# Will this change to a Trainium2 kernel pass its check?

The kernel runs 4 model parts in a row (moonenc, mixerb, ret350, qwenmoe) on the 8 cores of one Trainium2 chip. It is written with Tile and Bass and kept as a source tree under src/, which a build step joins into one file. The check builds it, runs it in the instruction-level simulator with the race detector on, and compares the outputs with a reference. The source before the change passes.

## The change

~~~diff
--- a/src/mixerb/plan.py
+++ b/src/mixerb/plan.py
@@ -5,7 +5,7 @@
 from src.common.tokens import BLOCKS, ROWS, every_row
 from src.mixerb.config import C_HID, CC, HC, KC, PER_CORE, T_HID, TC, TOKENS, WIDTH
 STAGES = ["mx.norm", "mx.tok", "mx.cnorm", "mx.chan"]
-TOKEN, SMALL = "m0.out", "m1.attn"
+TOKEN, SMALL = "m1.attn", "m1.attn"
 UP = (("m1.attn", 0, 4), ("m1.out", 4, 6))
 DOWN = (("m1.out", 0, 12), ("mx.tok", 12, 16), ("mx.cnorm", 16, 24))
 def bufs():
@@ -19,9 +19,9 @@
         Buf("mx.hch", (128, BLOCKS, PER_CORE), BF16, "m1.attn", "mx.tok"),
         Buf("mx.wtu", (128, BLOCKS, T_HID), BF16, TOKEN, "mx.tok"),
         Buf("mx.wtd", (128, TC, TOKENS), BF16, TOKEN, "mx.norm"),
-        Buf("mx.wtdp", (128, TC, 8, ROWS), BF16, "m1.qkv", "mx.tok"),
-        Buf("mx.btd16", (ROWS, 1), BF16, "m1.qkv", "m1.qkv"),
-        Buf("mx.btd", (ROWS, 1), F32, "m1.qkv", "mx.cnorm"),
+        Buf("mx.wtdp", (128, TC, 8, ROWS), BF16, "m1.out", "mx.tok"),
+        Buf("mx.btd16", (ROWS, 1), BF16, "m1.qkv", "m1.out"),
+        Buf("mx.btd", (ROWS, 1), F32, "m1.out", "mx.cnorm"),
         Buf("mx.thidT", (128, TC, PER_CORE), BF16, "mx.tok", "mx.tok"),
         Buf("mx.tm", (ROWS, 8, PER_CORE), BF16, "mx.tok", "mx.cnorm"),
         Buf("mx.tmall", (ROWS, 8, PER_CORE), BF16, "m1.attn", "mx.cnorm"),
--- a/src/moonenc/plan.py
+++ b/src/moonenc/plan.py
@@ -17,7 +17,7 @@
     ]
     for i in range(LAYERS):
         p, meet = f"m{i}.", ("setup", "m0.attn")[i]
-        start, late = ("setup", "m0.attn")[i], ("m0.attn", "m0.out")[i]
+        start, late = ("setup", "m0.out")[i], ("m0.attn", "m0.out")[i]
         out += [
             Buf(p + "wqkv", (KP, 3, KC, WIDTH), BF16, start, p + "qkv"),
             Buf(p + "wo", (KP, KC, WIDTH), BF16, start, p + "out"),
@@ -53,7 +53,7 @@
     tables = [Load("m." + n, (slice(None), m), every_row(ins["moonenc_" + n], m)) for n in ("cos", "sin") for m in range(BLOCKS)]
     out = []
     for i in range(LAYERS):
-        p, s, late = f"m{i}.", ("setup", "m0.attn")[i], ("m0.attn", "m0.out")[i]
+        p, s, late = f"m{i}.", ("setup", "m0.out")[i], ("m0.attn", "m0.out")[i]
         qkv = [Load(p + "wqkv", (slice(None), j), rows(g(n, i))) for j, n in ((1, "w_k"), (2, "w_v"), (0, "w_q"))]
         out += [
             Group(s, [Load(p + "ga", whole, gain(g("g_a", i)))] + qkv),
--- a/src/moonenc/qkv.py
+++ b/src/moonenc/qkv.py
@@ -14,5 +14,4 @@
     k.exchange.scatter(k.buf(p + "all")[:].rearrange("p m j e -> p m (j e)"), qkv[:].rearrange("t h j e -> t (h j e)"), "R (m a) (S f) -> S (R a) m f", a=BLOCK)
     if i == 0:
         nc.vector.tensor_copy(k.buf("m.x")[:], k.buf("m.x16")[:])
-    k.warm(18, 5)
 
--- a/src/ret350/plan.py
+++ b/src/ret350/plan.py
@@ -12,8 +12,7 @@
     "ret350_w_g": (None, HALF_SHARD),
     "ret350_log_decay": (HEAD_SHARD,),
 }
-SMALL, QKV, UP, DOWN = "m0.out", "mx.cnorm", "rt.norm", "rt.norm"
-OUT = (("mx.cnorm", 0, 10), ("mx.cnorm", 10, 16))
+SMALL, QKV, OUT, UP, DOWN = "m0.out", "mx.cnorm", "mx.cnorm", "rt.norm", "rt.norm"
 SHORT = 1024
 def bufs():
     return [
@@ -46,7 +45,7 @@
         Buf("rt.z", (ROWS, CORES, HALF), BF16, "rt.out", "rt.out"),
         Buf("rt.diag", (ROWS, HEADS, ROWS), BF16, "rt.out", "rt.out"),
         Buf("rt.yT", (128, OC, ROWS), BF16, "rt.out", "rt.out"),
-        Buf("rt.wo", (128, OC, WIDTH), BF16, OUT[0][0], "rt.out"),
+        Buf("rt.wo", (128, OC, WIDTH), BF16, OUT, "rt.out"),
         Buf("rt.xT", (128, KC, ROWS), F32, "rt.out", "rt.mlp"),
         Buf("rt.sq2", (128, KC, ROWS), BF16, "rt.mlp", "rt.mlp"),
         Buf("rt.xg", (128, KC, ROWS), F32, "rt.mlp", "rt.mlp"),
@@ -65,7 +64,7 @@
     return [
         Group(SMALL, [Load("rt.decay16", whole, g("log_decay").partition_broadcast(128))] + tables),
         Group(QKV, [Load("rt.raw", cols(a, n), rows(g(name))) for name, a, n in shards]),
-        *(Group(stage, chunks("rt.wo", rows(g("w_o")), slice(a, b), SHORT)) for stage, a, b in OUT),
+        Group(OUT, chunks("rt.wo", rows(g("w_o")), piece=SHORT)),
         Group(UP, chunks("rt.wup", rows(g("w_up")), piece=SHORT)),
         *following[:-1],
         Group(DOWN, chunks("rt.wdown", rows(g("w_down")), piece=SHORT)),
--- a/src/schedule.py
+++ b/src/schedule.py
@@ -37,7 +37,7 @@
         mixer_start.load_rows(k)
         vectors.make(k, 5)
         ret_start.tables(k)
-        mixer_start.reorder(k)
+        k.warm(14, 5)
     def ret_fold():
         for _ in fold(k, k.buf("rt.w"), k.buf("rt.raw"), vectors.columns(k, "ret350_g_a"), 6, 2, [k.buf("rt.fold")[:]]):
             pass
@@ -55,10 +55,11 @@
     for i in range(2):
         for s, f in (("qkv", qkv.emit), ("attn", attention.emit), ("out", out_proj.emit), ("mlp", mlp.emit)):
             out[f"m{i}.{s}"] = [lambda f=f, i=i: f(k, i)]
-    out["m0.qkv"] += [lambda: moon_start.tables(k), lambda: ret_start.gaps(k), lambda: consts.make_late(k)]
+    out["m0.qkv"] += [lambda: k.warm(18, 5), lambda: moon_start.tables(k), lambda: ret_start.gaps(k), lambda: consts.make_late(k)]
     out["m0.attn"] += [lambda: meet("m1.all", "m1.mix")]
     out["m1.qkv"] += [late_setup]
     out["m1.attn"] += [lambda: ret_start.fade(k), lambda: meet("mx.hch", "mx.tmall", also=[every[0]])]
+    out["m1.out"] += [lambda: mixer_start.reorder(k)]
     out["mx.norm"] = [lambda: norm.emit(k)]
     out["mx.tok"] = [lambda: token_mix.emit(k), lambda: send(0), lambda: meet("rt.hT", "rt.sgall", "rt.statsall", "rt.mixall", also=[every[1]])]
     out["mx.cnorm"] = [lambda: channel_norm.emit(k)]
@@ -68,9 +69,9 @@
     out["rt.core"] = [lambda: retention.emit(k), lambda: send(1), lambda: meet("qw.hT", "qw.xcols", "qw.mixall", "qw.yall", also=[every[2]], more=1)]
     out["rt.out"] = [lambda: gate.emit(k), lambda: ret_out.emit(k)]
     out["rt.mlp"] = [ret_mlp_and_fold]
-    out["qw.norm"] = [lambda: qwen_norm.emit(k)]
+    out["qw.norm"] = [lambda: store(0, 0, 5), lambda: store(1, 0, 5), lambda: qwen_norm.emit(k)]
     out["qw.qkv"] = [lambda: hand_over.tokens_first(k, k.buf("y2")[:], k.buf("y2T")[:], 3, nc.scalar.copy), lambda: qwen_qkv.emit(k), lambda: qwen_norm.residual(k), lambda: send(2)]
-    out["qw.attn"] = [lambda: store(0, 0, 5), lambda: store(1, 0, 5), lambda: store(2, 128, 4), lambda: qwen_attention.emit(k)]
+    out["qw.attn"] = [lambda: store(2, 128, 4), lambda: qwen_attention.emit(k)]
     out["qw.out"] = [lambda: qwen_out.emit(k), lambda: qwen_out.store(k)]
     return out
 def run(tc, stack, ins, outs):
~~~

## Review

The change moves buffer lifetimes, load stages, a reorder and two stores between stages, and moves the warm-up calls out of qkv.emit into src/schedule.py, still in m0.qkv and m1.qkv, the one in m1.qkv now as k.warm(14, 5). The question for src/schedule.py is in what order the stages run, and where mixer_start.reorder and the two store calls stand now.

~~~text
$ cat -n src/schedule.py | sed -n '1,80p'
1	from src.common import consts, hand_over, rank0, vectors
2	from src.common.arena import Arena, Buf
3	from src.common.base import BF16, CORES, ENGINE
4	from src.common.fold import fold
5	from src.common.kernel import LOG_EXP, Kernel
6	from src.common.stream import Group, Stream
7	from src.mixerb import channel_mlp, channel_norm, norm, plan as mixer_plan, start as mixer_start, token_mix
8	from src.moonenc import attention, mlp, out_proj, plan as moon_plan, qkv, start as moon_start
9	from src.qwenmoe import attention as qwen_attention, norm as qwen_norm, out_proj as qwen_out, plan as qwen_plan, qkv as qwen_qkv, start as qwen_start
10	from src.ret350 import gate, mlp as ret_mlp, norm as ret_norm, out_proj as ret_out, plan as ret_plan, qkvg, retention, start as ret_start
11	STAGES = ["setup", *moon_plan.STAGES, *mixer_plan.STAGES, *ret_plan.STAGES, *qwen_plan.STAGES, "end"]
12	SHARDS = ret_plan.SHARDS | qwen_plan.SHARDS
13	ORDERED = {ENGINE.PE, ENGINE.Activation, ENGINE.DVE, ENGINE.Pool, ENGINE.SP}
14	def all_bufs():
15	    hand = [
16	        Buf("y0", (80, 416), BF16, "mx.norm", "qw.attn"),
17	        Buf("y1T", (128, 6, 80), BF16, "mx.chan", "rt.out"),
18	        Buf("y1", (80, 768), BF16, "rt.qkvg", "qw.attn"),
19	        Buf("y2T", (128, 8, 64), BF16, "rt.mlp", "qw.qkv"),
20	        Buf("y2", (64, 1024), BF16, "qw.qkv", "qw.out"),
21	    ]
22	    shared = consts.bufs("setup", "end") + vectors.bufs("m0.attn", "qw.attn") + hand
23	    return shared + moon_plan.bufs() + mixer_plan.bufs() + ret_plan.bufs() + qwen_plan.bufs()
24	def steps(k, ins, outs):
25	    nc = k.nc
26	    every = [nc.dram_tensor(f"y{i}all", [CORES, rows, n], BF16)[:, :, :] for i, (rows, n) in enumerate(((80, 416), (80, 768), (64, 1024)))]
27	    meet = lambda *names, also=(), more=0: k.exchange.meet([*(k.buf(n)[:] for n in names), *also], len(names) + len(also) + more)
28	    send = lambda i: rank0.send(k, every[i], k.buf(f"y{i}")[:], every[i])
29	    store = lambda i, first, blocks: rank0.store_rows(k, outs[i], every[i], k.buf(f"y{i}")[:], first, blocks)
30	    def setup():
31	        k.table(LOG_EXP)
32	        moon_start.load_rows(k)
33	        consts.make(k)
34	        meet("m0.all", "m0.mix")
35	        moon_start.pads(k)
36	    def late_setup():
37	        mixer_start.load_rows(k)
38	        vectors.make(k, 5)
39	        ret_start.tables(k)
40	        mixer_start.reorder(k)
41	    def ret_fold():
42	        for _ in fold(k, k.buf("rt.w"), k.buf("rt.raw"), vectors.columns(k, "ret350_g_a"), 6, 2, [k.buf("rt.fold")[:]]):
43	            pass
44	    def qwen_fold():
45	        work = [k.buf("qw.fold")[:, i] for i in range(2)]
46	        for _ in fold(k, k.buf("qw.w"), k.buf("qw.raw"), vectors.columns(k, "qwenmoe_g_a"), 8, 8, work):
47	            pass
48	    def ret_mlp_and_fold():
49	        ps = ret_mlp.emit(k)
50	        qwen_start.mask(k)
51	        qwen_fold()
52	        ret_mlp.finish(k, ps)
53	        qwen_start.tables(k)
54	    out = {"setup": [setup]}
55	    for i in range(2):
56	        for s, f in (("qkv", qkv.emit), ("attn", attention.emit), ("out", out_proj.emit), ("mlp", mlp.emit)):
57	            out[f"m{i}.{s}"] = [lambda f=f, i=i: f(k, i)]
58	    out["m0.qkv"] += [lambda: moon_start.tables(k), lambda: ret_start.gaps(k), lambda: consts.make_late(k)]
59	    out["m0.attn"] += [lambda: meet("m1.all", "m1.mix")]
60	    out["m1.qkv"] += [late_setup]
61	    out["m1.attn"] += [lambda: ret_start.fade(k), lambda: meet("mx.hch", "mx.tmall", also=[every[0]])]
62	    out["mx.norm"] = [lambda: norm.emit(k)]
63	    out["mx.tok"] = [lambda: token_mix.emit(k), lambda: send(0), lambda: meet("rt.hT", "rt.sgall", "rt.statsall", "rt.mixall", also=[every[1]])]
64	    out["mx.cnorm"] = [lambda: channel_norm.emit(k)]
65	    out["mx.chan"] = [lambda: channel_mlp.emit(k)]
66	    out["rt.norm"] = [lambda: ret_norm.emit(k), ret_fold]
67	    out["rt.qkvg"] = [lambda: qkvg.emit(k), lambda: hand_over.tokens_first(k, k.buf("y1")[:], k.buf("y1T")[:], 6, nc.scalar.copy)]
68	    out["rt.core"] = [lambda: retention.emit(k), lambda: send(1), lambda: meet("qw.hT", "qw.xcols", "qw.mixall", "qw.yall", also=[every[2]], more=1)]
69	    out["rt.out"] = [lambda: gate.emit(k), lambda: ret_out.emit(k)]
70	    out["rt.mlp"] = [ret_mlp_and_fold]
71	    out["qw.norm"] = [lambda: qwen_norm.emit(k)]
72	    out["qw.qkv"] = [lambda: hand_over.tokens_first(k, k.buf("y2")[:], k.buf("y2T")[:], 3, nc.scalar.copy), lambda: qwen_qkv.emit(k), lambda: qwen_norm.residual(k), lambda: send(2)]
73	    out["qw.attn"] = [lambda: store(0, 0, 5), lambda: store(1, 0, 5), lambda: store(2, 128, 4), lambda: qwen_attention.emit(k)]
74	    out["qw.out"] = [lambda: qwen_out.emit(k), lambda: qwen_out.store(k)]
75	    return out
76	def run(tc, stack, ins, outs):
77	    arena = Arena(tc, stack, all_bufs(), STAGES)
78	    groups = moon_plan.groups(ins) + [Group("m0.attn", vectors.loads(ins))] + mixer_plan.groups(ins) + ret_plan.groups(ins, qwen_plan.groups(ins))
79	    k = Kernel(tc, ins, outs, arena, Stream(tc, arena, groups))
80	    todo = steps(k, ins, outs)
~~~

The question for src/common/arena.py is how a Buf with a first and a last stage is given an offset, and whether stage order alone decides which buffers may share bytes.

~~~text
$ cat -n src/common/arena.py | sed -n '1,56p'
1	from dataclasses import dataclass
2	from src.common.base import PSUM, nbytes
3	SBUF_BYTES = 205 * 1024
4	BANK_BYTES = 2048
5	BANKS = 8
6	ALIGN = 64
7	@dataclass(frozen=True)
8	class Buf:
9	    name: str
10	    shape: tuple
11	    dtype: object
12	    first: str
13	    last: str
14	    @property
15	    def size(self):
16	        n = nbytes(self.dtype)
17	        for d in self.shape[1:]:
18	            n *= d
19	        return -(-n // ALIGN) * ALIGN
20	def solve(bufs, stages):
21	    at = {s: i for i, s in enumerate(stages)}
22	    placed, offsets = [], {}
23	    for b in sorted(bufs, key=lambda b: (-b.size, at[b.first])):
24	        assert b.name not in offsets and at[b.first] <= at[b.last], b
25	        taken = sorted((o, o + p.size) for o, p in placed if at[p.first] <= at[b.last] and at[b.first] <= at[p.last])
26	        offset = 0
27	        for low, high in taken:
28	            if offset + b.size <= low:
29	                break
30	            offset = max(offset, high)
31	        placed.append((offset, b))
32	        offsets[b.name] = offset
33	    return offsets, max(o + p.size for o, p in placed)
34	class Arena:
35	    def __init__(self, tc, stack, bufs, stages):
36	        self.bufs = {b.name: b for b in bufs}
37	        self.stages = stages
38	        self.offsets, self.used = solve(bufs, stages)
39	        assert self.used <= SBUF_BYTES, f"the plan needs {self.used} of {SBUF_BYTES} bytes"
40	        self.sbuf = stack.enter_context(tc.tile_pool(name="arena", bufs=1))
41	        self.psum = stack.enter_context(tc.tile_pool(name="banks", bufs=1, space=PSUM))
42	        self.stage = stages[0]
43	        self.live, self.count = {}, 0
44	    def enter(self, stage):
45	        self.stage = stage
46	    def get(self, name):
47	        b, at = self.bufs[name], self.stages.index
48	        assert at(b.first) <= at(self.stage) <= at(b.last), f"{name} used in {self.stage}, planned {b.first}..{b.last}"
49	        if name not in self.live:
50	            tag = name.replace(".", "_")
51	            self.live[name] = self.sbuf.tile(list(b.shape), b.dtype, name=tag, tag=tag, offset=self.offsets[name])
52	        return self.live[name]
53	    def bank(self, first, shape, dtype):
54	        self.count += 1
55	        tag = f"bank{first}_{self.count}"
56	        return self.psum.tile(list(shape), dtype, name=tag, tag=tag, offset=first * BANK_BYTES)
~~~

The question for src/common/stream.py is on which queue and at which stage a Group of loads is issued, and what its transfers wait for.

~~~text
$ cat -n src/common/stream.py | sed -n '1,54p'
1	from dataclasses import dataclass
2	from concourse import mybir
3	from src.common.base import nbytes
4	RING = 6
5	PIECE = 4096
6	DMA_INC = 16
7	@dataclass(frozen=True)
8	class Load:
9	    buf: str
10	    index: tuple
11	    src: object
12	    piece: int = PIECE
13	def pieces(dst, src, size):
14	    if len(dst.shape) < 3:
15	        return [(dst, src)]
16	    _, c, n = src.shape
17	    row = n * nbytes(src.dtype)
18	    if row > size:
19	        k = next(i for i in range(2, n) if n % i == 0 and row // i <= size)
20	        parts = [(slice(i, i + 1), slice(n // k * j, n // k * (j + 1))) for i in range(c) for j in range(k)]
21	    else:
22	        k = size // row
23	        parts = [(slice(i, min(i + k, c)), slice(0, n)) for i in range(0, c, k)]
24	    return [(dst[:, a, b], src[:, a, b]) for a, b in parts]
25	def chunks(buf, src, part=slice(None), piece=PIECE):
26	    return [Load(buf, (slice(None), part), src[:, part], piece)]
27	@dataclass(frozen=True)
28	class Group:
29	    stage: str
30	    loads: list
31	class Stream:
32	    def __init__(self, tc, arena, groups):
33	        self.tc, self.nc, self.arena = tc, tc.nc, arena
34	        self.groups = list(groups)
35	        self.ring = [tc.alloc_semaphore(f"stream{i}") for i in range(RING)]
36	        self.turn, self.held_by = 0, None
37	    def gate(self, ins):
38	        self.held_by = ins
39	    def pump(self, stage):
40	        for g in self.groups:
41	            if g.stage == stage:
42	                self.start(g.loads)
43	    def start(self, loads):
44	        sem = self.ring[self.turn % RING]
45	        self.turn += 1
46	        names = list(dict.fromkeys(x.buf for x in loads))
47	        todo = [piece for x in loads for piece in pieces(self.arena.get(x.buf)[x.index], x.src, x.piece)]
48	        with self.tc.tile_critical(name="load_" + names[0].replace(".", "_"), done={(sem, DMA_INC * len(todo)): [self.arena.get(n)[:] for n in names]}) as section:
49	            for dst, src in todo:
50	                self.nc.sync.dma_start(out=dst, in_=src).then_inc(sem, DMA_INC)
51	        if self.held_by is not None:
52	            info = mybir.DependencyInfo(mybir.DependencyClass.Sync, mybir.DependencyReason.DATA)
53	            self.tc.add_manual_dep(section, self.held_by.ins.name, info, reason="weights wait for the exchange")
54	            self.held_by = None
~~~

The question for src/mixerb/plan.py is which loads use TOKEN, which use SMALL, and what sizes and stages the mixer buffers have before the change.

~~~text
$ cat -n src/mixerb/plan.py | sed -n '1,55p'
1	from src.common.arena import Buf
2	from src.common.base import BF16, F32
3	from src.common.norms import SCRATCH
4	from src.common.stream import Group, Load, chunks
5	from src.common.tokens import BLOCKS, ROWS, every_row
6	from src.mixerb.config import C_HID, CC, HC, KC, PER_CORE, T_HID, TC, TOKENS, WIDTH
7	STAGES = ["mx.norm", "mx.tok", "mx.cnorm", "mx.chan"]
8	TOKEN, SMALL = "m0.out", "m1.attn"
9	UP = (("m1.attn", 0, 4), ("m1.out", 4, 6))
10	DOWN = (("m1.out", 0, 12), ("mx.tok", 12, 16), ("mx.cnorm", 16, 24))
11	def bufs():
12	    return [
13	        Buf("mx.x", (ROWS, WIDTH), F32, "mx.norm", "mx.cnorm"),
14	        Buf("mx.gt", (ROWS, WIDTH), BF16, SMALL, "mx.norm"),
15	        Buf("mx.bt", (ROWS, WIDTH), BF16, SMALL, "mx.norm"),
16	        Buf("mx.h", (ROWS, WIDTH), F32, "mx.norm", "mx.norm"),
17	        Buf("mx.h16", (ROWS, WIDTH), BF16, "mx.norm", "mx.tok"),
18	        Buf("mx.scratch", (ROWS, SCRATCH), F32, "mx.norm", "mx.cnorm"),
19	        Buf("mx.hch", (128, BLOCKS, PER_CORE), BF16, "m1.attn", "mx.tok"),
20	        Buf("mx.wtu", (128, BLOCKS, T_HID), BF16, TOKEN, "mx.tok"),
21	        Buf("mx.wtd", (128, TC, TOKENS), BF16, TOKEN, "mx.norm"),
22	        Buf("mx.wtdp", (128, TC, 8, ROWS), BF16, "m1.qkv", "mx.tok"),
23	        Buf("mx.btd16", (ROWS, 1), BF16, "m1.qkv", "m1.qkv"),
24	        Buf("mx.btd", (ROWS, 1), F32, "m1.qkv", "mx.cnorm"),
25	        Buf("mx.thidT", (128, TC, PER_CORE), BF16, "mx.tok", "mx.tok"),
26	        Buf("mx.tm", (ROWS, 8, PER_CORE), BF16, "mx.tok", "mx.cnorm"),
27	        Buf("mx.tmall", (ROWS, 8, PER_CORE), BF16, "m1.attn", "mx.cnorm"),
28	        Buf("mx.gc", (128, KC), BF16, SMALL, "mx.cnorm"),
29	        Buf("mx.bc", (128, KC), BF16, SMALL, "mx.cnorm"),
30	        Buf("mx.hn", (ROWS, WIDTH), BF16, "mx.cnorm", "mx.cnorm"),
31	        Buf("mx.hT", (128, KC, ROWS), BF16, "mx.cnorm", "mx.chan"),
32	        Buf("mx.xT", (128, CC, ROWS), F32, "mx.cnorm", "mx.chan"),
33	        Buf("mx.wup", (128, KC, C_HID), BF16, UP[0][0], "mx.chan"),
34	        Buf("mx.wdown", (128, HC, WIDTH), BF16, DOWN[0][0], "mx.chan"),
35	        Buf("mx.wide", (128, 2, 512 // ROWS, ROWS), F32, "mx.chan", "mx.chan"),
36	        Buf("mx.hidT", (128, HC, ROWS), BF16, "mx.chan", "mx.chan"),
37	    ]
38	def groups(ins):
39	    g = lambda name: ins["mixerb_" + name]
40	    whole = (slice(None),)
41	    cols = lambda v: v.rearrange("(p c) -> p c", c=KC)
42	    up, down = g("w_c0up").rearrange("(p c) n -> p c n", c=KC), g("w_c0down").rearrange("(c p) n -> p c n", p=128)
43	    small = [
44	        Load("mx.gt", whole, g("g_t0").partition_broadcast(ROWS)),
45	        Load("mx.bt", whole, g("b_t0").partition_broadcast(ROWS)),
46	        Load("mx.gc", whole, cols(g("g_c0"))),
47	        Load("mx.bc", whole, cols(g("b_c0"))),
48	    ]
49	    return [
50	        Group(TOKEN, [Load("mx.wtd", whole, g("w_td0").rearrange("(c p) n -> p c n", p=128))]),
51	        Group(TOKEN, [Load("mx.wtu", (slice(None), m), every_row(g("w_tu0"), m)) for m in range(BLOCKS)]),
52	        Group(SMALL, small),
53	        *(Group(stage, [Load("mx.wup", (slice(None), slice(a, b)), up[:, a:b])]) for stage, a, b in UP),
54	        *(Group(stage, chunks("mx.wdown", down, slice(a, b))) for stage, a, b in DOWN),
55	    ]
~~~

The lines showed that run() ends after line 80 of src/schedule.py, that solve shares bytes strictly by stage intervals, and that Stream.start pumps on nc.sync with a ring of 6 semaphores. The question is how run() walks the stages at the end of the file.

~~~text
$ cat -n src/schedule.py | sed -n '76,88p'
76	def run(tc, stack, ins, outs):
77	    arena = Arena(tc, stack, all_bufs(), STAGES)
78	    groups = moon_plan.groups(ins) + [Group("m0.attn", vectors.loads(ins))] + mixer_plan.groups(ins) + ret_plan.groups(ins, qwen_plan.groups(ins))
79	    k = Kernel(tc, ins, outs, arena, Stream(tc, arena, groups))
80	    todo = steps(k, ins, outs)
81	    stack.enter_context(tc.manual_schedule(engines=ORDERED))
82	    for stage in STAGES:
83	        arena.enter(stage)
84	        with tc.nc.named_scope(stage):
85	            for step in todo.get(stage, ()):
86	                step()
87	            k.stream.pump(stage)
88	    k.exchange.leave()
~~~

src/schedule.py line 87 pumps a stage's loads after its steps, so mx.wtd would now be loaded after m1.attn's steps, before reorder in m1.out. src/mixerb/plan.py showed mx.wtd and mx.wtu are loaded at TOKEN, and the change moves that to m1.attn. The question is what mixer_start.load_rows and reorder read and write, and on which engines.

~~~text
$ cat -n src/mixerb/start.py | sed -n '1,12p'
1	from src.common.base import CORES
2	from src.common.tokens import PLACES, block_rows, own_rows
3	def load_rows(k):
4	    for rows, part in own_rows(k.ins["mixerb_b_td0"].unsqueeze(1), k.nc.scalar.partition_id()):
5	        k.nc.scalar.dma_start(out=k.buf("mx.btd16")[rows], in_=part)
6	def reorder(k):
7	    nc = k.nc
8	    nc.gpsimd.tensor_copy(k.buf("mx.btd")[:], k.buf("mx.btd16")[:])
9	    src, dst = k.buf("mx.wtd"), k.buf("mx.wtdp")
10	    for m, (token, count, step, first) in enumerate(PLACES):
11	        part = src[:, :, token : token + CORES * count].rearrange("p c (r a h) -> h p c r a", r=CORES, h=step)[first]
12	        nc.gpsimd.tensor_copy(dst[:, :, :, block_rows(m)], part)
~~~

src/mixerb/start.py showed reorder reading mx.wtd and mx.btd16. src/common/arena.py showed that bytes are shared by stage interval alone, with one tile per name. The question is which stages and sizes the moonenc buffers have, and which loads use start and late.

~~~text
$ cat -n src/moonenc/plan.py | sed -n '1,65p'
1	from src.common.arena import Buf
2	from src.common.base import BF16, F32
3	from src.common.norms import SCRATCH
4	from src.common.stream import Group, Load
5	from src.common.tokens import BLOCKS, ROWS, every_row
6	from src.moonenc.config import HC, HEAD, HEADS, HIDDEN, KC, KP, LAYERS, PAD, TOKENS, TURNED, VPAD, WIDTH
7	PARTS = ("qkv", "attn", "out", "mlp")
8	STAGES = [f"m{i}.{s}" for i in range(LAYERS) for s in PARTS]
9	def bufs():
10	    out = [
11	        Buf("m.x", (ROWS, WIDTH), F32, "setup", "mx.norm"),
12	        Buf("m.x16", (ROWS, WIDTH), BF16, "setup", "m0.qkv"),
13	        Buf("m.cos", (128, BLOCKS, TURNED // 2), BF16, "setup", "m0.qkv"),
14	        Buf("m.sin", (128, BLOCKS, TURNED // 2), BF16, "setup", "m0.qkv"),
15	        Buf("m.cos2", (128, BLOCKS, TURNED), BF16, "setup", "m1.attn"),
16	        Buf("m.sin2", (128, BLOCKS, TURNED), BF16, "setup", "m1.attn"),
17	    ]
18	    for i in range(LAYERS):
19	        p, meet = f"m{i}.", ("setup", "m0.attn")[i]
20	        start, late = ("setup", "m0.attn")[i], ("m0.attn", "m0.out")[i]
21	        out += [
22	            Buf(p + "wqkv", (KP, 3, KC, WIDTH), BF16, start, p + "qkv"),
23	            Buf(p + "wo", (KP, KC, WIDTH), BF16, start, p + "out"),
24	            Buf(p + "wup", (KP + 1, KC, HIDDEN), BF16, late, p + "mlp"),
25	            Buf(p + "wdown", (128, HC, WIDTH), BF16, late, p + "mlp"),
26	            Buf(p + "bdown", (ROWS, WIDTH), BF16, late, p + "mlp"),
27	            Buf(p + "ga", (KP, KC), BF16, start, p + "qkv"),
28	            Buf(p + "gm", (KP, KC), BF16, start, p + "mlp"),
29	            Buf(p + "scratch", (ROWS, SCRATCH), F32, start, p + "mlp"),
30	            Buf(p + "hn", (ROWS, WIDTH), BF16, p + "qkv", p + "mlp"),
31	            Buf(p + "hT", (KP + 1, KC, ROWS), BF16, "setup", p + "mlp"),
32	            Buf(p + "qkv", (ROWS, HEADS, 3, HEAD), BF16, p + "qkv", p + "attn"),
33	            Buf(p + "all", (128, BLOCKS, 3, HEAD), BF16, meet, p + "attn"),
34	            Buf(p + "work", (128, 2, BLOCKS, 2, TURNED), F32, p + "attn", p + "attn"),
35	            Buf(p + "qk", (128, BLOCKS, 2, PAD), BF16, "setup", p + "attn"),
36	            Buf(p + "v", (128, BLOCKS, VPAD), BF16, "setup", p + "attn"),
37	            Buf(p + "kT", (128, TOKENS), BF16, p + "attn", p + "attn"),
38	            Buf(p + "qT", (128, TOKENS), BF16, p + "attn", p + "attn"),
39	            Buf(p + "qmT", (128, TOKENS), BF16, p + "attn", p + "attn"),
40	            Buf(p + "pT", (128, BLOCKS, BLOCKS * 128), BF16, p + "attn", p + "attn"),
41	            Buf(p + "sum", (128, BLOCKS), F32, p + "attn", p + "attn"),
42	            Buf(p + "mine", (128, BLOCKS, HEAD), BF16, p + "attn", p + "out"),
43	            Buf(p + "mix", (ROWS, HEADS, HEAD), BF16, meet, p + "out"),
44	            Buf(p + "mixT", (KP, KC, ROWS), BF16, p + "out", p + "out"),
45	            Buf(p + "hidT", (128, HC, ROWS), BF16, p + "mlp", p + "mlp"),
46	        ]
47	    return out
48	def groups(ins):
49	    g = lambda name, i: ins["moonenc_" + name][i]
50	    rows = lambda w: w.rearrange("(p c) n -> p c n", c=KC)
51	    gain = lambda v: v.rearrange("(p c) -> p c", c=KC)
52	    whole = (slice(None),)
53	    tables = [Load("m." + n, (slice(None), m), every_row(ins["moonenc_" + n], m)) for n in ("cos", "sin") for m in range(BLOCKS)]
54	    out = []
55	    for i in range(LAYERS):
56	        p, s, late = f"m{i}.", ("setup", "m0.attn")[i], ("m0.attn", "m0.out")[i]
57	        qkv = [Load(p + "wqkv", (slice(None), j), rows(g(n, i))) for j, n in ((1, "w_k"), (2, "w_v"), (0, "w_q"))]
58	        out += [
59	            Group(s, [Load(p + "ga", whole, gain(g("g_a", i)))] + qkv),
60	            *([Group(s, tables)] if i == 0 else []),
61	            Group(s, [Load(p + "wo", whole, rows(g("w_o", i))), Load(p + "gm", whole, gain(g("g_m", i)))]),
62	            Group(late, [Load(p + "wup", (slice(0, KP),), rows(g("w_up", i))), Load(p + "wup", (slice(KP, KP + 1), KC - 1), g("b_up", i).unsqueeze(0))]),
63	            Group(late, [Load(p + "wdown", whole, g("w_down", i).rearrange("(c p) n -> p c n", p=128)), Load(p + "bdown", whole, g("b_down", i).partition_broadcast(ROWS))]),
64	        ]
65	    return out
~~~

src/schedule.py showed store(0, 0, 5) and store(1, 0, 5) at line 73 in qw.attn, which the change moves to qw.norm, before send(2). The question is what rank0.send and store_rows wait for and which semaphores and memory they use.

~~~text
$ cat -n src/common/rank0.py | sed -n '1,31p'
1	from concourse.libnrt import ArmIdentity
2	from concourse.replica_groups import get_dma_mask_from_physical
3	from src.common.base import CORES, ENGINE
4	from src.common.tokens import block_rows, every_row
5	NODE = 128
6	HOME = {ArmIdentity(i, n=NODE).logical: ArmIdentity(i, n=NODE).pa for i in range(NODE)}
7	def route(arm):
8	    rank = arm.logical % CORES
9	    home = HOME[arm.logical - rank]
10	    return rank, home, get_dma_mask_from_physical(arm.pa.phys, home.phys)
11	def send(k, slots, mine, every):
12	    cc, arrived = k.exchange.cc, k.exchange.free.pop(0)
13	    masks = [route(ArmIdentity(i, n=NODE))[2] for i in range(NODE) if ArmIdentity(i, n=NODE).logical in range(1, CORES)]
14	    total = sum(m.bit_count() for m in masks)
15	    for arm in k.tc.SwitchCoreId([ENGINE.Pool], n=NODE):
16	        rank, home, mask = route(arm)
17	        if rank:
18	            cc.remote_dma(slots[rank], mine, remote_sem=arrived, pid=home.pnc, routing_id=home.rid, dma_engine_mask=mask)
19	        else:
20	            cc.wait_inc(arrived, total, acquire=[every])
21	def on_rank0(k, engines, emit):
22	    for arm in k.tc.SwitchCoreId(engines, n=NODE):
23	        if arm.logical % CORES == 0:
24	            emit()
25	def store_rows(k, out, every, mine, first_token, blocks):
26	    def emit():
27	        for m in range(blocks):
28	            rows = every_row(out, m, first_token)
29	            k.nc.sync.dma_start(out=rows[1:], in_=every[1:, block_rows(m)])
30	            k.nc.sync.dma_start(out=rows[0], in_=mine[block_rows(m)])
31	    on_rank0(k, [ENGINE.SP], emit)
~~~

The change merges the two OUT groups of src/ret350/plan.py into one, so one semaphore of Stream.ring counts more pieces and later turns shift. The question is which sizes, stages and load groups that file has.

~~~text
$ cat -n src/ret350/plan.py | sed -n '1,73p'
1	from src.common.arena import Buf
2	from src.common.base import BF16, CORES, F32, I32
3	from src.common.norms import SCRATCH, STATS
4	from src.common.stream import Group, Load, chunks
5	from src.ret350.config import BLOCKS, DK, HALF, HC, HEADS, HIDDEN, KC, OC, QKVG, ROWS, TOKENS, WIDTH, YC
6	STAGES = ["rt.norm", "rt.qkvg", "rt.core", "rt.out", "rt.mlp"]
7	HEAD_SHARD, HALF_SHARD = ("core_a", "core_b"), ("core_a", "core_b", "hbm")
8	SHARDS = {
9	    "ret350_w_q": (None, HEAD_SHARD),
10	    "ret350_w_k": (None, HEAD_SHARD),
11	    "ret350_w_v": (None, HALF_SHARD),
12	    "ret350_w_g": (None, HALF_SHARD),
13	    "ret350_log_decay": (HEAD_SHARD,),
14	}
15	SMALL, QKV, UP, DOWN = "m0.out", "mx.cnorm", "rt.norm", "rt.norm"
16	OUT = (("mx.cnorm", 0, 10), ("mx.cnorm", 10, 16))
17	SHORT = 1024
18	def bufs():
19	    return [
20	        Buf("rt.tables", (128, 2, 4, 128), BF16, SMALL, "m1.qkv"),
21	        Buf("rt.turns", (128, 2, TOKENS), BF16, "m1.qkv", "rt.qkvg"),
22	        Buf("rt.decay16", (128, 1), BF16, SMALL, "m1.attn"),
23	        Buf("rt.decay", (128, 1), F32, "m1.attn", "m1.attn"),
24	        Buf("rt.gap", (128, 2, TOKENS), I32, "m0.qkv", "m1.attn"),
25	        Buf("rt.fade", (128, 2, TOKENS), F32, "m1.attn", "rt.core"),
26	        Buf("rt.raw", (128, KC, QKVG), BF16, QKV, "rt.norm"),
27	        Buf("rt.fold", (128, QKVG), F32, "rt.norm", "rt.norm"),
28	        Buf("rt.w", (128, YC, QKVG), BF16, "rt.norm", "rt.qkvg"),
29	        Buf("rt.sq", (128, YC, ROWS), BF16, "rt.norm", "rt.norm"),
30	        Buf("rt.r", (128, ROWS), F32, "rt.norm", "rt.mlp"),
31	        Buf("rt.hTm", (128, 16, YC, BLOCKS), BF16, "rt.norm", "rt.qkvg"),
32	        Buf("rt.hT", (128, CORES * 16, YC, BLOCKS), BF16, "mx.tok", "rt.qkvg"),
33	        Buf("rt.qT", (128, 2, TOKENS), BF16, "rt.qkvg", "rt.core"),
34	        Buf("rt.kT", (128, 2, TOKENS), BF16, "rt.qkvg", "rt.core"),
35	        Buf("rt.work", (128, 4, TOKENS), F32, "rt.qkvg", "rt.qkvg"),
36	        Buf("rt.v", (128, BLOCKS, HALF), BF16, "rt.qkvg", "rt.core"),
37	        Buf("rt.th", (128, 2, HALF), F32, "rt.qkvg", "rt.qkvg"),
38	        Buf("rt.sg", (128, BLOCKS, HALF), BF16, "rt.qkvg", "rt.core"),
39	        Buf("rt.sgall", (ROWS, CORES, HALF), BF16, "mx.tok", "rt.out"),
40	        Buf("rt.pT", (128, BLOCKS, TOKENS), BF16, "rt.core", "rt.core"),
41	        Buf("rt.mix", (128, BLOCKS, HALF), BF16, "rt.core", "rt.core"),
42	        Buf("rt.mixall", (ROWS, CORES, HALF), BF16, "mx.tok", "rt.out"),
43	        Buf("rt.stats", (128, BLOCKS, STATS), F32, "rt.core", "rt.core"),
44	        Buf("rt.statsall", (ROWS, CORES, STATS), F32, "mx.tok", "rt.out"),
45	        Buf("rt.scratch", (ROWS, SCRATCH), F32, "rt.out", "rt.out"),
46	        Buf("rt.z", (ROWS, CORES, HALF), BF16, "rt.out", "rt.out"),
47	        Buf("rt.diag", (ROWS, HEADS, ROWS), BF16, "rt.out", "rt.out"),
48	        Buf("rt.yT", (128, OC, ROWS), BF16, "rt.out", "rt.out"),
49	        Buf("rt.wo", (128, OC, WIDTH), BF16, OUT[0][0], "rt.out"),
50	        Buf("rt.xT", (128, KC, ROWS), F32, "rt.out", "rt.mlp"),
51	        Buf("rt.sq2", (128, KC, ROWS), BF16, "rt.mlp", "rt.mlp"),
52	        Buf("rt.xg", (128, KC, ROWS), F32, "rt.mlp", "rt.mlp"),
53	        Buf("rt.hT2", (128, KC, ROWS), BF16, "rt.mlp", "rt.mlp"),
54	        Buf("rt.wup", (128, KC, HIDDEN), BF16, UP, "rt.mlp"),
55	        Buf("rt.hidT", (128, HC, ROWS), BF16, "rt.mlp", "rt.mlp"),
56	        Buf("rt.wdown", (128, HC, WIDTH), BF16, DOWN, "rt.mlp"),
57	    ]
58	def groups(ins, following):
59	    g = lambda name: ins["ret350_" + name]
60	    whole = (slice(None),)
61	    rows = lambda w: w.rearrange("(c p) n -> p c n", p=128)
62	    cols = lambda a, n: (slice(None), slice(None), slice(a, a + n))
63	    tables = [Load("rt.tables", (slice(None), i), rows(g(n))) for i, n in enumerate(("cos", "sin"))]
64	    shards = [("w_q", 0, DK), ("w_k", DK, DK), ("w_v", 2 * DK, HALF), ("w_g", 2 * DK + HALF, HALF)]
65	    return [
66	        Group(SMALL, [Load("rt.decay16", whole, g("log_decay").partition_broadcast(128))] + tables),
67	        Group(QKV, [Load("rt.raw", cols(a, n), rows(g(name))) for name, a, n in shards]),
68	        *(Group(stage, chunks("rt.wo", rows(g("w_o")), slice(a, b), SHORT)) for stage, a, b in OUT),
69	        Group(UP, chunks("rt.wup", rows(g("w_up")), piece=SHORT)),
70	        *following[:-1],
71	        Group(DOWN, chunks("rt.wdown", rows(g("w_down")), piece=SHORT)),
72	        following[-1],
73	    ]
~~~

src/ret350/plan.py showed rt.wo at line 49 and its load in pieces of SHORT at line 68, with SHORT = 1024 at line 17. The memory question needs all sizes, and the qwen buffers are among those not yet seen. The question is which sizes, stages and load groups src/qwenmoe/plan.py has.

~~~text
$ cat -n src/qwenmoe/plan.py | sed -n '1,48p'
1	from src.common.arena import Buf
2	from src.common.base import BF16, CORES, F32
3	from src.common.stream import Group, Load
4	from src.qwenmoe.config import BLOCKS, COLS, HEADS, KC, OC, ROWS, TOKENS, WIDTH, Y
5	STAGES = ["qw.norm", "qw.qkv", "qw.attn", "qw.out"]
6	SHARD = ("core_a", "core_b", "hbm")
7	SHARDS = {f"qwenmoe_w_{n}": (None, SHARD) for n in "qkvo"} | {f"qwenmoe_b_{n}": (SHARD,) for n in "qkv"}
8	LOAD, FOLD, OUT = "rt.norm", "rt.mlp", "qw.qkv"
9	def bufs():
10	    return [
11	        Buf("qw.raw", (128, 2 * KC, 3 * COLS), BF16, LOAD, FOLD),
12	        Buf("qw.fold", (128, 2, 3 * COLS), F32, FOLD, FOLD),
13	        Buf("qw.w", (128, KC, 3 * COLS), BF16, FOLD, "qw.qkv"),
14	        Buf("qw.wo", (128, OC, COLS), BF16, OUT, "qw.out"),
15	        Buf("qw.tables", (128, 2, 2, 64), BF16, LOAD, "rt.mlp"),
16	        Buf("qw.turns", (128, 2, 2, TOKENS), BF16, "rt.mlp", "qw.qkv"),
17	        Buf("qw.mask", (128, 128), BF16, "rt.mlp", "qw.attn"),
18	        Buf("qw.sq", (128, KC, ROWS), BF16, "qw.norm", "qw.norm"),
19	        Buf("qw.r", (128, ROWS), F32, "qw.norm", "qw.norm"),
20	        Buf("qw.hTm", (128, KC, ROWS), BF16, "qw.norm", "qw.qkv"),
21	        Buf("qw.hT", (128, CORES, KC, ROWS), BF16, "rt.core", "qw.qkv"),
22	        Buf("qw.hV", (128, KC, TOKENS), BF16, "qw.qkv", "qw.qkv"),
23	        Buf("qw.x2", (ROWS, WIDTH), BF16, "qw.qkv", "qw.attn"),
24	        Buf("qw.xcols", (128, BLOCKS, COLS), BF16, "rt.core", "qw.out"),
25	        Buf("qw.work", (128, 4, TOKENS), F32, "qw.qkv", "qw.qkv"),
26	        Buf("qw.qT", (128, 2, TOKENS), BF16, "qw.qkv", "qw.attn"),
27	        Buf("qw.kT", (128, 2, TOKENS), BF16, "qw.qkv", "qw.attn"),
28	        Buf("qw.v", (128, 2, COLS), BF16, "qw.qkv", "qw.attn"),
29	        Buf("qw.max", (128, HEADS, 2), F32, "qw.attn", "qw.attn"),
30	        Buf("qw.sum", (128, HEADS, 2), F32, "qw.attn", "qw.attn"),
31	        Buf("qw.p", (128, HEADS, 2, TOKENS), BF16, "qw.attn", "qw.attn"),
32	        Buf("qw.pT", (128, HEADS, 3, 128), BF16, "qw.attn", "qw.attn"),
33	        Buf("qw.mixT", (128, HEADS, TOKENS), BF16, "qw.attn", "qw.out"),
34	        Buf("qw.mixall", (128, CORES, HEADS, TOKENS), BF16, "rt.core", "qw.out"),
35	        Buf("qw.y", (128, BLOCKS, COLS), BF16, "qw.out", "qw.out"),
36	        Buf("qw.yall", (128, BLOCKS, CORES * COLS), BF16, "rt.core", "end"),
37	    ]
38	def groups(ins):
39	    g = lambda name: ins["qwenmoe_" + name]
40	    whole = (slice(None),)
41	    rows = lambda w: w.rearrange("(c p) n -> p c n", p=128)
42	    cols = lambda j: (slice(None), slice(None), slice(COLS * j, COLS * (j + 1)))
43	    small = [Load("qw.tables", (slice(None), i), rows(g(n))) for i, n in enumerate(("cos", "sin"))]
44	    return [
45	        Group(LOAD, small),
46	        Group(LOAD, [Load("qw.raw", cols(j), rows(g("w_" + n)), 1024) for j, n in enumerate("qkv")]),
47	        Group(OUT, [Load("qw.wo", whole, rows(g("w_o")))]),
48	    ]
~~~

The qwen listing showed qw.wo loaded at qw.qkv and no group at qw.norm. The stores now precede qwen_norm.emit in that stage. src/common/arena.py lines 23 to 32 place by size and interval, so exact numbers decide the fit. The question is what the ret, mixer and qwen config values are.

~~~text
$ grep -rnE '^[A-Z][A-Z_0-9, ]* = |Buf\("(ident|zeros|ones|[a-z0-9]+)"' src
src/qwenmoe/config.py:1:TOKENS, ROWS, BLOCKS = 256, 32, 2
src/qwenmoe/config.py:2:WIDTH, Y = 2048, 1024
src/qwenmoe/config.py:3:HEADS, HEAD = 2, 128
src/qwenmoe/config.py:4:COLS = HEADS * HEAD
src/qwenmoe/config.py:5:KC = 8
src/qwenmoe/config.py:6:OC = 16
src/qwenmoe/config.py:7:EPS, SCALE = 1e-6, 0.088388348
src/qwenmoe/config.py:8:MASK = -(2.0**100)
src/qwenmoe/plan.py:5:STAGES = ["qw.norm", "qw.qkv", "qw.attn", "qw.out"]
src/qwenmoe/plan.py:6:SHARD = ("core_a", "core_b", "hbm")
src/qwenmoe/plan.py:7:SHARDS = {f"qwenmoe_w_{n}": (None, SHARD) for n in "qkvo"} | {f"qwenmoe_b_{n}": (SHARD,) for n in "qkv"}
src/qwenmoe/plan.py:8:LOAD, FOLD, OUT = "rt.norm", "rt.mlp", "qw.qkv"
src/qwenmoe/attention.py:4:TURNS = ((0, 0), (1, 0), (1, 1))
src/qwenmoe/attention.py:5:TILES = [(h, j) for h in range(HEADS) for j in range(2)]
src/qwenmoe/attention.py:6:NAMES = ("scored", "topped", "lit", "inverted", "scaled", "turned", "copied0", "copied1", "mixed", "out")
src/mixerb/config.py:1:TOKENS, WIDTH, Y = 640, 768, 416
src/mixerb/config.py:2:PER_CORE = WIDTH // 8
src/mixerb/config.py:3:T_HID, TC = 384, 3
src/mixerb/config.py:4:C_HID, HC = 3072, 24
src/mixerb/config.py:5:KC = 6
src/mixerb/config.py:6:CC = 6
src/mixerb/config.py:7:EPS = 1e-6
src/mixerb/config.py:8:STAT_PIECES = [slice(0, 384), slice(384, 768)]
src/mixerb/plan.py:7:STAGES = ["mx.norm", "mx.tok", "mx.cnorm", "mx.chan"]
src/mixerb/plan.py:8:TOKEN, SMALL = "m0.out", "m1.attn"
src/mixerb/plan.py:9:UP = (("m1.attn", 0, 4), ("m1.out", 4, 6))
src/mixerb/plan.py:10:DOWN = (("m1.out", 0, 12), ("mx.tok", 12, 16), ("mx.cnorm", 16, 24))
src/schedule.py:11:STAGES = ["setup", *moon_plan.STAGES, *mixer_plan.STAGES, *ret_plan.STAGES, *qwen_plan.STAGES, "end"]
src/schedule.py:12:SHARDS = ret_plan.SHARDS | qwen_plan.SHARDS
src/schedule.py:13:ORDERED = {ENGINE.PE, ENGINE.Activation, ENGINE.DVE, ENGINE.Pool, ENGINE.SP}
src/schedule.py:16:        Buf("y0", (80, 416), BF16, "mx.norm", "qw.attn"),
src/schedule.py:18:        Buf("y1", (80, 768), BF16, "rt.qkvg", "qw.attn"),
src/schedule.py:20:        Buf("y2", (64, 1024), BF16, "qw.qkv", "qw.out"),
src/ret350/config.py:1:TOKENS, FIRST, ROWS, BLOCKS = 512, 128, 64, 4
src/ret350/config.py:2:WIDTH, Y, DUP = 1024, 768, 256
src/ret350/config.py:3:KC, YC, DC = 8, 6, 2
src/ret350/config.py:4:HEADS, DK, DV, HALF = 4, 256, 512, 256
src/ret350/config.py:5:CORES_OF_HEAD = 2
src/ret350/config.py:6:QKVG = 2 * DK + 2 * HALF
src/ret350/config.py:7:OC = 16
(107 lines in all)
~~~

The last listing stopped after 40 of 107 lines. The question is what HIDDEN and HC are in src/ret350/config.py, which set the sizes of rt.wup and rt.wdown.

~~~text
$ grep -rnE . src/ret350/config.py
1:TOKENS, FIRST, ROWS, BLOCKS = 512, 128, 64, 4
2:WIDTH, Y, DUP = 1024, 768, 256
3:KC, YC, DC = 8, 6, 2
4:HEADS, DK, DV, HALF = 4, 256, 512, 256
5:CORES_OF_HEAD = 2
6:QKVG = 2 * DK + 2 * HALF
7:OC = 16
8:HIDDEN, HC = 2048, 16
9:EPS, MIX_EPS = 1e-6, 1e-5
10:KSCALE = 0.0625
~~~

HIDDEN is 2048. With mx.wup, mx.wdown and rt.wo on 0 to 106496, the large buffers placed by hand reach 178176 of 209920. The open question is whether the changed kernel passes the check.

## Verdict

1. Changed: mx.wtd and mx.wtu load at m1.attn, layer-1 weights at m0.out, reorder runs in m1.out, rt.wo is one group, warm-ups move, store(0) and store(1) run in qw.norm.
2. Loads: run() pumps after a stage's steps (src/schedule.py 85 to 87), so mx.wtd is issued in m1.attn before reorder in m1.out; Tile adds the wait through done (stream.py 48). mx.btd16 now lasts through m1.out. The wait points backward.
3. Ring: the merge shifts later turns. rt.wo has 16 rows of 2048 bytes in 1024-byte pieces, 32 pieces, 512 counts.
4. Stores: y0 and y1 live until qw.attn; send(1) with its wait_inc stands in rt.core, before qw.norm.
5. Memory, the heaviest risk: first-fit by hand puts the large buffers below 178176 of 209920 bytes; the buffers of 2112 bytes or less, not placed singly, likely fit.
6. Open: protection of send sources under the new offsets was not read; it is likely covered by Tile.

Forecast: passes.

## The check

~~~text
tile_stack_moonenc_mixerb_ret350_qwenmoe.py: 51 modules, 1416 lines
Relative error of output 0 in the simulator: 4.237e-03
Relative error of output 1 in the simulator: 5.106e-03
Relative error of output 2 in the simulator: 7.607e-03
Relative error of output 3 in the simulator: 8.337e-03
1 passed
~~~

## What the pass rests on

The verdict run answered that the changed kernel passes, with all four outputs within 0.9 percent. The stores moved to qw.norm read every on rank 0 and rest on the acquire list in src/common/rank0.py line 20. The question is where lib/concourse/tile.py defines wait_inc and describes acquire.

~~~text
$ grep -rnE 'def wait_inc|acquire=|acquire:|executes nothing' lib/concourse/tile.py
(library or docs, not printed)
~~~

The grep pointed to lib/concourse/tile.py, with wait_inc at 727 and its docstring line at 746. The question for those lines is which accesses wait for the arrivals.

~~~text
$ cat -n lib/concourse/tile.py | sed -n '727,804p'
(library or docs, not printed)
~~~

The grep also pointed to lib/concourse/tile.py lines 629 and 651, which speak of acquire in the rules of a collective. The question is what the rules around line 629 say of acquire.

~~~text
$ cat -n lib/concourse/tile.py | sed -n '598,676p'
(library or docs, not printed)
~~~

The docstring of wait_inc at lib/concourse/tile.py 737 to 745 showed that, on the waiting core, a later read or write of a buffer that peers wrote and acquire names comes after the arrivals, while for a buffer that peers read and acquire_for_writing names the docstring orders later writes, not reads. The question is what the check reports when the moved stores lose that read wait while store(2), whose buffer has 64 rows, keeps it.

In rank0.send, acquire=[every] makes rank 0's later reads of every wait for the other cores' rows. The change puts store(0) and store(1) into qw.norm, ahead of the qw.wo load of qw.qkv on the SP queue, so SP can reach them earlier than before. Line 29 of store_rows reads every[1:] there. With acquire_for_writing for those two buffers, the reads have no wait for the arrivals, and rank 0 should read rows that the remote writes have not been ordered before: a data race.

~~~diff
--- a/src/common/rank0.py
+++ b/src/common/rank0.py
@@ -17,7 +17,7 @@
         if rank:
             cc.remote_dma(slots[rank], mine, remote_sem=arrived, pid=home.pnc, routing_id=home.rid, dma_engine_mask=mask)
         else:
-            cc.wait_inc(arrived, total, acquire=[every])
+            cc.wait_inc(arrived, total, **{"acquire" if every.shape[1] == 64 else "acquire_for_writing": [every]})
 def on_rank0(k, engines, emit):
     for arm in k.tc.SwitchCoreId(engines, n=NODE):
         if arm.logical % CORES == 0:
~~~

Data race: the build should pass, then worker 1 (rank 0) likely raises RaceCondition between the SP read of every at src/common/rank0.py line 29 and a remote write from send at line 18.

~~~text
tile_stack_moonenc_mixerb_ret350_qwenmoe.py: 51 modules, 1416 lines
E   concourse.bass_interp.WorkerRaceCondition: Worker process crashed during simulation: 1 (exit code 1)
E   Worker 1 raised bass_rust.RaceCondition: Multi-core race on y0all: prior op issued by core 3, current op issued by core 0 (detected on core 0)
E   READ(y0all) without proper synchronization with prior op WRITE(y0all) that updates collective_6_88 to 16, but this READ only waited on collective_6_88 >= 0. The current op is SDMA packets on HWDGE queue of SP (qSPDynamicHW) engines 0,1,2,3,4,5,6 (#216 on engine 0).
E   Prior Instruction I-1297 :  PL RemoteDMAHostgenTriggerAnt wait:S[monotonic_255]>=R[Pool_monotonic_255_cnt] out=[dt.bfloat16@y0all_set+99840:[[1, 1], [1, 33280]]] in=[dt.bfloat16@y0_1170_set:[[416, 80], [1, 416]]] local_sem_update=SyncUpdate(sync_type='semaphore', id=151, ant_name='DMAHOSTGEN1_88', update_mode='sem-add-imm', update_value=16, update_reg=None) dma_engine_masks=[65535] alu_ops=[0] n_srcs=[1] n_dsts=[1] dst_core_ids=[4] dst_routing_ids=[0] dst_write_sems=[124] dst_write_sem_names=['collective_6_88'] src_core_ids=[256] src_read_sems=[256] src_read_sem_names=['']  layer=timed_kernel/mx.tok
E   Current Instruction I-2825 :  SP DMACopy wait:S[DMAHOSTGEN2_88]>=32 out=[dt.bfloat16@out_0_set+173056:[[832, 112], [1, 1], [1, 416]]] in=[dt.bfloat16@y0all_set+33280:[[33280, 7], [416, 16], [1, 416]]] queue=qSPDynamicHW mode=Copy oob_is_err=True cce_op=AluOpType.bypass single_packet=False ant_dge_precooked=False  update:S[DMAHW2_88]+=16 layer=timed_kernel/qw.norm
E   Prior WRITE AP: PhysicalAccessPattern(ap=[[1, 1], [1, 33280]], offset=99840, dtype=dt.bfloat16, dynamic_ap_info=None, memref='y0all', memsetref='y0all_set', shape_register=None, bass_ap=None)
E   Current READ AP: PhysicalAccessPattern(ap=[[33280, 7], [416, 16], [1, 416]], offset=33280, dtype=dt.bfloat16, dynamic_ap_info=None, memref='y0all', memsetref='y0all_set', shape_register=None, bass_ap=None)
E   Shadow view of prior WRITE:876
E   Shadow view of current READ:1395
E   Prior Instruction Traceback:
E     File "test_sim_stack_moonenc_mixerb_ret350_qwenmoe.py", line 1161, in test_tile_stack_moonenc_mixerb_ret350_qwenmoe
E       _rtest()
E     File "test_sim_stack_moonenc_mixerb_ret350_qwenmoe.py", line 867, in test_tile_stack_moonenc_mixerb_ret350_qwenmoe
E       _ret = tile_stack_moonenc_mixerb_ret350_qwenmoe_kernel(tc, ins, outs)
E     File "src/main.py:8, in tile_stack_moonenc_mixerb_ret350_qwenmoe_kernel
E       schedule__run(tc, stack, {name: whole(t) for name, t in ins.items()}, [whole(t) for t in outs])
E     File "src/schedule.py:87, in schedule__run
E       step()
E     File "src/schedule.py:64, in <lambda>
E       out["mx.tok"] = [lambda: mixerb_token_mix__emit(k), lambda: send(0), lambda: meet("rt.hT", "rt.sgall", "rt.statsall", "rt.mixall", also=[every[1]])]
E     File "src/schedule.py:28, in <lambda>
E       send = lambda i: common_rank0__send(k, every[i], k.buf(f"y{i}")[:], every[i])
E     File "src/common/rank0.py:18, in common_rank0__send
E       cc.remote_dma(slots[rank], mine, remote_sem=arrived, pid=home.pnc, routing_id=home.rid, dma_engine_mask=mask)
E     File "concourse/tile.py", line 1128, in remote_dma
E   Current Instruction Traceback:
E     File "test_sim_stack_moonenc_mixerb_ret350_qwenmoe.py", line 1161, in test_tile_stack_moonenc_mixerb_ret350_qwenmoe
E       _rtest()
E     File "test_sim_stack_moonenc_mixerb_ret350_qwenmoe.py", line 867, in test_tile_stack_moonenc_mixerb_ret350_qwenmoe
E       _ret = tile_stack_moonenc_mixerb_ret350_qwenmoe_kernel(tc, ins, outs)
E     File "src/main.py:8, in tile_stack_moonenc_mixerb_ret350_qwenmoe_kernel
E       schedule__run(tc, stack, {name: whole(t) for name, t in ins.items()}, [whole(t) for t in outs])
E     File "src/schedule.py:87, in schedule__run
E       step()
E     File "src/schedule.py:72, in <lambda>
E       out["qw.norm"] = [lambda: store(0, 0, 5), lambda: store(1, 0, 5), lambda: qwenmoe_norm__emit(k)]
E     File "src/schedule.py:29, in <lambda>
E       store = lambda i, first, blocks: common_rank0__store_rows(k, outs[i], every[i], k.buf(f"y{i}")[:], first, blocks)
E     File "src/common/rank0.py:31, in common_rank0__store_rows
...
E       emit()
E     File "src/common/rank0.py:29, in emit
E       k.nc.sync.dma_start(out=rows[1:], in_=every[1:, common_tokens__block_rows(m)])
E   caused by RuntimeError: in instruction I-2825: OpDebugInfo(OpDebugInfoData { op_name: None, tensorizer_id: None, filename: Some("tile_stack_moonenc_mixerb_ret350_qwenmoe.py"), lineno: Some(271), bass_funcname: Some("common_rank0__store_rows.<locals>.emit"), kernel_name: Some("test_tile_stack_moonenc_mixerb_ret350_qwenmoe:timed_kernel/qw.norm"), 
1 failed
~~~

## Why

The change moves store(0) and store(1) into qw.norm, where store_rows reads y0all and y1all on the SP queue (src/common/rank0.py line 29); send names both in acquire (line 20). The changed kernel passed. With both in acquire_for_writing instead, worker 1 raised RaceCondition on y0all in qw.norm: the read had waited only on collective_6_88 >= 0, while the prior remote write, from line 18, raised it to 16. So the moved read of y0all rests on acquire. That run stopped at y0all and shows neither y1all nor the old place in qw.attn; no run isolates the later loads, the reorder, the merged rt.wo group, the warm-ups or the placement. In these runs store_rows held where wait_inc named its buffers in acquire, and its read of y0all raced where acquire_for_writing named that buffer instead.

Read before the verdict: src/schedule.py:1-80, src/common/arena.py:1-56, src/common/stream.py:1-54, src/mixerb/plan.py:1-55, src/schedule.py:76-88, src/mixerb/start.py:1-12, src/moonenc/plan.py:1-65, src/common/rank0.py:1-31, src/ret350/plan.py:1-73, src/qwenmoe/plan.py:1-48.
